# Will this change to a Trainium2 kernel pass its check?

The kernel runs 4 model parts in a row (deberta, vae, musicgen, opt350) on the 8 cores of one Trainium2 chip. It is written with Tile and Bass and kept as a source tree under src/, which a build step joins into one file. The check builds it, runs it in the instruction-level simulator with the race detector on, and compares the outputs with a reference. The source before the change passes.

## The change

~~~diff
--- a/src/common/exchange.py
+++ b/src/common/exchange.py
@@ -35,6 +35,16 @@
                 there = out[64 * rank:64 * rank + 64]
                 self.cc.remote_dma_fused([transfer(there, in_, self.cc.sems[i], **to) for to in every_core(arm)])
         self.cc.wait_inc(self.cc.sems[i], 2 * 2, acquire=[out])
+    def swap(self, i, pieces):
+        for arm in self.arms():
+            rank = arm.logical % 8
+            to = [address(arm, r, 16) for r in (rank, rank ^ 1)]
+            ends = lambda out: [bass.Dst(out, rid=t["routing_id"], pnc=t["pid"], write_sem=self.cc.sems[i].sem) for t in to]
+            moves = [([in_], ends(out)) for out, in_ in pieces(rank % 2)]
+            mask = to[0]["dma_engine_mask"]
+            self.cc.remote_dma_fused([bass.RemoteDMATransfer(dma_engine_mask=mask, pieces=moves, alu_op=bass.HOSTGEN_ALU_COPY)])
+    def swapped(self, i, outs):
+        self.cc.wait_inc(self.cc.sems[i], 2 * 16, acquire=outs)
     def collect(self, i, homes):
         for arm in self.arms():
             rank = arm.logical % 8
--- a/src/deberta/attention.py
+++ b/src/deberta/attention.py
@@ -1,7 +1,6 @@
 from concourse import mybir
 from src.common.gemm import backwards
-from src.deberta.config import HEADS, TOKENS
-from src.deberta.qkv import keep_values, value_pairs
+from src.deberta.config import HALF, HEADS, KB, TOKENS
 ALU, ACT = mybir.AluOpType, mybir.ActivationFunctionType
 LOWEST = -3.0e38
 UNITS = 5 * HEADS
@@ -52,8 +51,6 @@
     def turn(self, u):
         if u < UNITS:
             self.pe.after(self.act, self.at["exp"][u])
-        if u == 0:
-            self.pe.after(self.act, max(self.at.pop(("v", 6)), self.at.pop(("v", 7))))
         if u > 0:
             self.pe.after(self.dve, max(self.at["keep_a"].get(u - 1, 0), self.at["send"].get(u - 4, 0)))
         if u < UNITS:
@@ -75,12 +72,15 @@
         self.pe.after(self.dve, self.at["out"][u])
         ps = self.arena.bank_bf(6)[p0:128, 512:640]
         self.at["turn_out"][u] = self.pe.up(self.nc.tensor.transpose(ps, self.d.mix[:, i, c0:c0 + 128 - p0], self.k.consts.eye[:]))
-    def values(self, i, bank):
-        ps = self.arena.bank(bank)[:, 0:384]
-        for out, lhsT, rhs, start, stop in value_pairs(self.d, i, ps):
-            mm = self.nc.tensor.matmul(out, lhsT, rhs, start=start, stop=stop)
+    def turn_own(self):
+        d = self.d
+        self.pe.after(self.dve, self.at["top"][UNITS - 1])
+        ps = self.arena.bank_bf(0)[:, 0:KB * 2 * HALF].rearrange("p (a h t) -> p a h t", h=2, t=HALF)
+        for a in range(KB):
+            for h in range(2):
+                mm = self.nc.tensor.transpose(ps[:, a, h, :], d.x_own[:, h, 128 * a:128 * a + 128], self.k.consts.eye[0:HALF, 0:HALF])
         self.act.after(self.pe, self.pe.up(mm))
-        self.at["v", bank] = self.act.up(keep_values(self.nc.scalar.copy, self.d, i, ps))
+        self.act.up(self.nc.scalar.copy(d.xoT[:].rearrange("p a (h t) -> p a h t", h=2), ps))
     def keep_a(self, u):
         self.dve.after(self.pe, self.at["turn_out"].get(u - 3, self.at["turn_a"][u]))
         if u > 1:
@@ -130,8 +130,6 @@
             self.negate(n)
         if live(1):
             self.exp(n - 1)
-        if n < 2:
-            self.values(6 + 2 * n, 6 + n)
         if n >= 2:
             self.turn(n - 2)
         if live(3):
@@ -145,6 +143,8 @@
             self.send(n - 5)
         if live(3):
             self.mix(n - 3)
+        if n == UNITS + 1:
+            self.turn_own()
 def attend(k, d, send_early):
     a, psum = Attention(k, d), k.arena.psum
     with k.sections.open("d_attend") as s:
@@ -155,14 +155,13 @@
         s.dve.last(d.mixA, d.mix, d.b, *d.s, *d.pT, *d.win, d.small, psum)
         s.act.last(*d.s, *d.p, *d.pT, d.small, psum)
         s.pool.last(d.small)
-        s.pe.last(*d.qT, *d.kT, *d.p, *d.pT, d.v, d.mix, d.xT, d.w_qkv[2], k.consts.eye, psum)
-        s.act.last(d.v)
+        s.pe.last(*d.qT, *d.kT, *d.p, *d.pT, d.v, d.mix, k.consts.eye, psum)
     send_early()
     with k.sections.open("d_attend_end") as s:
         a.enter(s)
         for n in range(UNITS, UNITS + 5):
             a.tick(n)
         s.dve.last(d.mixB, d.mix, d.b, *d.pT, d.small, psum)
-        s.act.last(d.s[0], d.p[0], *d.pT, d.small, psum)
-        s.pe.last(*d.p, *d.pT, d.v, d.mix, k.consts.eye, psum)
+        s.act.last(d.s[0], d.p[0], *d.pT, d.small, d.xoT, psum)
+        s.pe.last(*d.p, *d.pT, d.v, d.mix, d.x_own, k.consts.eye, psum)
 
--- a/src/deberta/layer.py
+++ b/src/deberta/layer.py
@@ -1,24 +1,29 @@
 from src.common.exchange import Exchange
-from src.deberta import attention, ffn, out, qkv
+from src.deberta import attention, ffn, load, out, qkv
 def project_and_mix(k, d):
-    qkv.project(k, d)
-    qkv.pick_own(k, d)
-    mix_and_swap(k, d)
+    outs = [(d.gotA[:], d.mixA[:]), (d.gotB[64:128], d.mixB[64:128])]
+    keys = [t[:] for t in d.kT]
+    with Exchange(k, [*(out for out, _ in outs), *keys, d.v[:]], 5) as x:
+        load.second(k, d)
+        load.third(k, d)
+        qkv.project(k, d)
+        for i, buffers in enumerate((keys, keys, [d.v[:]])):
+            x.swap(2 + i, lambda p: qkv.places(d, p)[i])
+        for i, buffers in enumerate((keys, keys, [d.v[:]])):
+            x.swapped(2 + i, buffers)
+        load.own_tokens(k, d)
+        incs = []
+        send = lambda: incs.append(x.send(len(incs), *outs[len(incs)], rearrange="R p S t -> S p R t"))
+        attention.attend(k, d, send)
+        send()
+        for i in range(2):
+            x.wait(i, incs[i], outs[i][0])
 def feed_forward(k, d, load_tokens, load_up):
     out.project_out(k, d)
     load_tokens()
     ffn.expand(k, d)
     load_up()
     ffn.contract(k, d)
-def mix_and_swap(k, d):
-    outs = [(d.gotA[:], d.mixA[:]), (d.gotB[64:128], d.mixB[64:128])]
-    with Exchange(k, [out for out, _ in outs], 2) as x:
-        incs = []
-        send = lambda: incs.append(x.send(len(incs), *outs[len(incs)], rearrange="R p S t -> S p R t"))
-        attention.attend(k, d, send)
-        send()
-        for i in range(2):
-            x.wait(i, incs[i], outs[i][0])
 def home(d):
     return d.home[:], lambda rank: d.home[:, rank], d.y0[:]
 def store_output(k, d, only):
--- a/src/deberta/load.py
+++ b/src/deberta/load.py
@@ -1,23 +1,32 @@
 import concourse.bass as bass
-from src.deberta.config import HEADS, TOKENS, WINDOW
+from src.deberta.config import DIM, HEADS, TOKENS, WINDOW
 def first(k, d):
-    x = k.ins["deberta_x"]
-    def tokens(*tiles):
-        for j in tiles:
-            k.stream.load(d.x[j], (d.x[j][:], x[128 * j:128 * j + 128, :]))
+    x = k.ins["deberta_x"][:, :].rearrange("(i q p) c -> p i q c", i=5, q=2)
+    def tokens(*pairs):
+        for i in pairs:
+            k.stream.load(d.x[i], (d.x[i][:], x[:, i]))
     def weight(i, name):
         k.stream.rows(d.w_qkv[i], k.ins["deberta_w_" + name][:, :])
-    tokens(0, 1)
+    tokens(0)
     weight(2, "v")
-    tokens(2, 3)
+    tokens(1, 2)
     weight(1, "k")
-    tokens(4, 5, 6, 7, 8, 9)
+    tokens(3, 4)
     weight(0, "q")
     k.start.load(d.b_rows, *((d.b_rows[i:i + 1, :], k.ins["deberta_b_" + n][:].unsqueeze(0)) for i, n in enumerate("qkv")))
 def second(k, d):
+    k.nc.gpsimd.keepalive_nop([k.nc.gpsimd.lower_ap(d.x[3][:])])
     for h in range(HEADS):
         source = bass.AP(k.ins["deberta_pos_bias"], h * (2 * TOKENS - 1) + 128 - k.parity_g * 128, [[1, 128], [1, WINDOW]])
         k.side.load(d.win[h], (d.win[h][:], source))
+def own_tokens(k, d):
+    x = k.ins["deberta_x"][:, :]
+    def rows(start, span, n):
+        view = x[bass.ds(start, span), :]
+        return bass.AP(view.tensor, view.offset, [[DIM, n], [128 * DIM, 2], [1, DIM]])
+    near = rows(k.rank_g * 16, 144, 16)
+    far = rows(k.rank_g // 2 * 256 + k.rank_g % 2 * 64 + 256, 192, 64)
+    k.side.load(d.x_own, (d.x_own[0:16], near), (d.x_own[16:80], far))
 def third(k, d):
     k.stream.hold(d.win[2][:])
     rows = k.ins["deberta_w_o"][:, :].rearrange("(g c) n -> c g n", c=192)
--- a/src/deberta/plan.py
+++ b/src/deberta/plan.py
@@ -7,8 +7,12 @@
         self.w_up = [at(f"d_w_up{i}", [128, KB, 768], BF, DEBERTA_UP + 9_216 * i) for i in range(4)]
         self.w_down = [at(f"d_w_down{i}", [128, 6, KB * 128], BF, DEBERTA_DOWN + 9_216 * i) for i in range(4)]
         o = DEBERTA_TOKENS
-        self.xT = at("d_xT", [128, KB, TOKENS], BF, o)
-        self.x = [at(f"d_x{i}", [128, KB * 128], BF, o + 15_360 + 1_536 * i) for i in range(10)]
+        self.xT = at("d_xT", [128, KB, QUERIES], BF, o)
+        self.k_own = [at(f"d_k_own{i}", [128, 128 * n], BF, o + 7_680 + 1_024 * i) for i, n in enumerate((4, 1))]
+        self.k2_own = [at("d_k2_own0", [128, 256], BF, o + 8_960), at("d_k2_own1", [64, 128], BF, o + 9_472)]
+        self.v_own = at("d_v_own", [128, 5, 192], BF, o + 9_728)
+        self.x_own = at("d_x_own", [HALF, 2, KB * 128], BF, o + 11_648)
+        self.x = [at(f"d_x{i}", [128, 2, KB * 128], BF, o + 15_360 + 3_072 * i) for i in range(5)]
         self.s = [at(f"d_s{i}", [128, TOKENS], F32, o + 15_360 + 5_120 * i) for i in range(2)]
         self.p = [at(f"d_p{i}", [128, TOKENS], BF, o + 25_600 + 2_560 * i) for i in range(2)]
         o += 30_720
@@ -23,7 +27,6 @@
         self.win = [at(f"d_win{h}", [128, WINDOW], BF, o + 4_608 * h) for h in range(3)]
         o += 13_824
         self.pT = [at(f"d_pT{i}", [128, 10, 128], BF, o + 2_560 * i) for i in range(2)]
-        self.xqT = at("d_xqT", [128, KB, QUERIES], BF, o)
         o += 7_680
         self.mixA = at("d_mixA", [128, 8, HALF], BF, o)
         self.mixB = at("d_mixB", [128, 8, HALF], BF, o + 1_280)
--- a/src/deberta/qkv.py
+++ b/src/deberta/qkv.py
@@ -1,16 +1,8 @@
 import concourse.bass as bass
 from concourse import mybir
 from src.common.gemm import backwards
-from src.deberta.config import DIM, KB, QUERIES, TOKENS
+from src.deberta.config import DIM, KB, QUERIES
 ALU, ACT = mybir.AluOpType, mybir.ActivationFunctionType
-CHUNKS = ((0, 512), (512, 1024), (1024, 1280))
-def value_pairs(d, i, ps):
-    for j in range(2):
-        for a in range(KB):
-            lhsT = d.xT[:, a, 128 * (i + j):128 * (i + j) + 128]
-            yield ps[:, 192 * j:192 * j + 192], lhsT, d.w_qkv[2][:, a, :], a == 0, a == KB - 1
-def keep_values(copy, d, i, ps):
-    return copy(d.v[:, i:i + 2, :], ps.rearrange("p (n c) -> p n c", c=192))
 class Project:
     def __init__(self, k, d, s):
         self.k, self.d, self.s, self.nc = k, d, s, k.nc
@@ -21,8 +13,9 @@
         if i > 3:
             self.pe.after(*self.kept[i - 4])
         ps = self.k.arena.bank_bf(i % 4)[:, 0:DIM].rearrange("p (a t) -> p a t", t=128)
+        pair = d.x[i][:].rearrange("p q c -> p (q c)")
         for b in range(KB):
-            mm = nc.tensor.transpose(ps[:, b, :], d.x[i][:, 128 * b:128 * b + 128], eye[:])
+            mm = nc.tensor.transpose(ps[:, b, :], pair[:, bass.ds(self.k.parity_t * DIM + 128 * b, 128)], eye[:])
         self.pe.up(mm)
         out = d.xT[:, :, 128 * i:128 * i + 128]
         if i % 2:
@@ -34,7 +27,7 @@
     def group(self, width, needs, pairs, keep, engine):
         bank = self.claim(needs)
         ps = self.k.arena.bank(4 + bank)[:, 0:width]
-        for i, (out, lhsT, rhs, start, stop) in enumerate(pairs(ps)):
+        for out, lhsT, rhs, start, stop in pairs(ps):
             mm = self.nc.tensor.matmul(out, lhsT, rhs, start=start, stop=stop)
         engine.after(self.pe, self.pe.up(mm))
         self.busy[bank] = [(engine, engine.up(keep(ps)))]
@@ -53,77 +46,71 @@
             self.pe.after(steps, n)
         self.jobs += 1
         return (self.jobs - 1) % 4
-    def keys(self, chunk):
-        d, (c0, c1) = self.d, CHUNKS[chunk]
-        needs = [self.kept[i] for i in (c1 // 128 - 1, c1 // 128 - 2)]
-        pairs = lambda ps: [(ps, d.w_qkv[1][:, a, 0:128], d.xT[:, a, c0:c1], a == 0, a == KB - 1) for a in range(KB)]
-        keep = lambda ps: self.nc.scalar.activation(d.kT[0][:, c0:c1], ps, ACT.Identity, bias=d.b[:, 1:2])
-        self.group(c1 - c0, needs, pairs, keep, self.act)
-    def keys_of_head_2(self):
+    def tiles(self, i0, i1):
+        return slice(128 * i0, 128 * i1), [self.kept[i] for i in range(max(i0, i1 - 2), i1)]
+    def keys(self, i0, i1, out):
+        d, (cols, needs) = self.d, self.tiles(i0, i1)
+        pairs = lambda ps: [(ps, d.w_qkv[1][:, a, 0:128], d.xT[:, a, cols], a == 0, a == KB - 1) for a in range(KB)]
+        keep = lambda ps: self.nc.scalar.activation(out[:], ps, ACT.Identity, bias=d.b[:, 1:2])
+        self.group(128 * (i1 - i0), needs, pairs, keep, self.act)
+    def keys_of_head_2(self, out, *parts):
         d, nc, w = self.d, self.nc, self.d.w_qkv[1][:, :, 128:192]
-        for chunks in ((0, 1), (2,)):
-            banks = [self.claim([self.kept[i] for i in (6, 7, 8, 9)]) for _ in chunks]
-            outs = [self.k.arena.bank(4 + b)[64 * (c % 2):64 * (c % 2) + 64, 0:CHUNKS[c][1] - CHUNKS[c][0]] for b, c in zip(banks, chunks)]
-            for a in range(KB):
-                for ps, c in zip(outs, chunks):
-                    mm = nc.tensor.matmul(ps, w[:, a, :], d.xT[:, a, CHUNKS[c][0]:CHUNKS[c][1]], start=a == 0, stop=a == KB - 1)
-            self.act.after(self.pe, self.pe.up(mm))
-            for bank, ps, c in zip(banks, outs, chunks):
-                rows = slice(64 * (c % 2), 64 * (c % 2) + 64)
-                keep = nc.scalar.activation(d.kT[1][rows, CHUNKS[c][0]:CHUNKS[c][1]], ps, ACT.Identity, bias=d.b[rows, 4:5])
-                self.busy[bank] = [(self.act, self.act.up(keep))]
-    def values(self, i):
-        keep = lambda ps: keep_values(self.nc.vector.tensor_copy, self.d, i, ps)
-        self.group(384, [self.kept[i], self.kept[i + 1]], lambda ps: value_pairs(self.d, i, ps), keep, self.dve)
-    def queries(self, half, c0, c1, needs):
+        banks = [self.claim(self.tiles(*part)[1]) for part in parts]
+        rows = [slice(64 * h, 64 * h + 64) for h in range(len(parts))]
+        outs = [self.k.arena.bank(4 + b)[r, 0:128 * (i1 - i0)] for b, r, (i0, i1) in zip(banks, rows, parts)]
+        for a in range(KB):
+            for ps, part in zip(outs, parts):
+                mm = nc.tensor.matmul(ps, w[:, a, :], d.xT[:, a, self.tiles(*part)[0]], start=a == 0, stop=a == KB - 1)
+        self.act.after(self.pe, self.pe.up(mm))
+        for bank, ps, r in zip(banks, outs, rows):
+            keep = nc.scalar.activation(out[r], ps, ACT.Identity, bias=d.b[r, 4:5])
+            self.busy[bank] = [(self.act, self.act.up(keep))]
+    def values(self, *tiles):
+        d, n = self.d, len(tiles)
+        pairs = lambda ps: [(ps[:, 192 * j:192 * j + 192], d.xT[:, a, 128 * i:128 * i + 128], d.w_qkv[2][:, a, :], a == 0, a == KB - 1)
+                            for j, i in enumerate(tiles) for a in range(KB)]
+        keep = lambda ps: self.nc.vector.tensor_copy(d.v_own[:, tiles[0]:tiles[0] + n, :], ps.rearrange("p (n c) -> p n c", c=192))
+        self.group(192 * n, [self.kept[i] for i in tiles], pairs, keep, self.dve)
+    def queries(self, half, c0, c1):
         d, parts = self.d, ((0, 128),) if half == 0 else ((0, 64), (64, 128))
         width = 128 if half == 0 else 64
         w = d.w_qkv[0][:, :, 128 * half:128 * half + width]
-        pairs = lambda ps: [(ps[p0:p1], w[:, a, :], d.xqT[:, a, c0:c1], a == 0, a == KB - 1) for a in range(KB) for p0, p1 in parts]
+        pairs = lambda ps: [(ps[p0:p1], w[:, a, :], d.xT[:, a, c0:c1], a == 0, a == KB - 1) for a in range(KB) for p0, p1 in parts]
         keep = lambda ps: self.nc.vector.tensor_scalar(
             backwards(d.qT[half][:, c0:c1]), ps.rearrange("p (n t) -> p n t", t=128), d.b[:, 3 * half:3 * half + 1], 0.125, ALU.add, ALU.mult)
-        self.group(c1 - c0, needs, pairs, keep, self.dve)
-    def pick(self):
-        d, part = self.d, [self.d.xT[:].ap[0][0], 128]
-        view = d.xT[:, :, bass.ds(self.k.parity_v * 128, TOKENS - 128)]
-        source = bass.AP(view.tensor, view.offset, [part, [TOKENS, KB], [256, 5], [1, 128]])
-        self.dve.up(self.nc.vector.tensor_copy(d.xqT[:].rearrange("p a (i q) -> p a i q", q=128), source))
-        return [(self.dve, self.dve.n)]
+        self.group(c1 - c0, [], pairs, keep, self.dve)
 def project(k, d):
     with k.sections.open("d_project") as s:
-        p = Project(k, d, s)
+        p, part = Project(k, d, s), k.arena.part
         p.turn(0)
         p.turn(1)
-        p.values(0)
+        p.values(0, 1)
         p.turn(2)
         p.turn(3)
         p.biases()
+        p.keys(0, 4, d.k_own[0])
+        p.keys_of_head_2(d.k2_own[0], (0, 2), (2, 4))
+        s.act.last(d.k_own[0], d.k2_own[0])
         p.turn(4)
-        p.values(2)
-        p.turn(5)
-        p.keys(0)
-        for i in (6, 7, 8, 9):
-            p.turn(i)
-        p.keys(1)
-        for steps, n in (p.kept[i] for i in (7, 9)):
-            p.dve.after(steps, n)
-        p.dve.after(p.dve)
-        picked = p.pick()
-        p.keys_of_head_2()
+        s.dve.last(part(0))
+        p.keys(4, 5, d.k_own[1])
+        p.keys_of_head_2(d.k2_own[1], (4, 5))
+        s.act.last(d.k_own[1], d.k2_own[1], d.xT, d.b, part(0), part(3), part(6))
+        p.values(2, 3)
         p.values(4)
-        p.keys(2)
-        for half in range(2):
-            p.queries(half, 0, 384, picked)
-            p.queries(half, 384, QUERIES, picked)
-        s.pe.last(*d.x, d.xT, d.xqT, *d.w_qkv, k.arena.psum, k.consts.eye)
-        s.pe.last(d.b_rows)
-        s.act.last(d.xT, *d.kT, k.arena.psum, d.b)
-        s.dve.last(d.xT, d.xqT, d.v, *d.qT, d.b, k.arena.psum)
-def pick_own(k, d):
-    part = [d.xT[:].ap[0][0], 128]
-    own = d.xoT[:].rearrange("p a (h t) -> p a h t", h=2)
-    for start, span, n, at in ((k.rank_g * 16, 144, 16, 0), (k.rank_g // 2 * 256 + k.rank_g % 2 * 64 + 256, 192, 64, 16)):
-        view = d.xT[:, :, bass.ds(start, span)]
-        source = bass.AP(view.tensor, view.offset, [part, [TOKENS, KB], [128, 2], [1, n]])
-        k.nc.gpsimd.tensor_copy(own[:, :, :, at:at + n], source)
+        s.dve.last(d.v_own)
+        p.queries(0, 0, 384)
+        p.queries(0, 384, QUERIES)
+        s.dve.last(d.qT[0])
+        p.queries(1, 0, 384)
+        p.queries(1, 384, QUERIES)
+        s.pe.last(*d.x, d.xT, *d.w_qkv, k.consts.eye, d.b_rows, *k.arena.parts)
+        s.dve.last(d.xT, d.qT[1], d.b, part(3), part(6))
+def places(d, p):
+    at = lambda i: slice(128 * (2 * i + p), 128 * (2 * i + p) + 128)
+    low, high = slice(0, 64), slice(64, 128)
+    first = [(d.kT[0][:, at(i)], d.k_own[0][:, 128 * i:128 * i + 128]) for i in range(4)]
+    first += [(d.kT[1][r, at(i)], d.k2_own[0][r, 128 * (i % 2):128 * (i % 2) + 128]) for i, r in enumerate((low, low, high, high))]
+    second = [(d.kT[0][:, at(4)], d.k_own[1][:]), (d.kT[1][low, at(4)], d.k2_own[1][:])]
+    return first, second, [(d.v[:, 2 * i + p, :], d.v_own[:, i, :]) for i in range(5)]
 
--- a/src/schedule.py
+++ b/src/schedule.py
@@ -37,7 +37,7 @@
         self.start = Stream(tc, self.nc.scalar, "start", 2)
         self.side = Stream(tc, self.nc.gpsimd, "side", 4)
     def read_index(self):
-        self.parity_v = self.nc.vector.partition_id() % 2
+        self.parity_t = self.nc.tensor.partition_id() % 2
         self.rank_g = self.nc.gpsimd.partition_id()
         self.parity_g = self.rank_g % 2
 def params(k, stream, layer, prefix, names, slot):
@@ -82,20 +82,17 @@
         k = Kernel(tc, ins, outs, stack)
         nc = k.nc
         d, e, m, o = DebertaPlan(k.arena), VaePlan(k.arena), MusicgenPlan(k.arena), OptPlan(k.arena)
-        k.read_index()
         k.consts.load_eye(k.start)
         deberta_load.first(k, d)
         keep_warm(k, 4, 8, k.consts.ones)
+        k.read_index()
         tables.load(k, tables.LN_EXP)
-        nc.gpsimd.keepalive_nop([nc.gpsimd.lower_ap(d.x[6][:])])
-        deberta_load.second(k, d)
-        deberta_load.third(k, d)
         k.dp = params(k, k.side, "d", "deberta_", DEBERTA_VECTORS, 0)
+        deberta.project_and_mix(k, d)
         k.consts.load_rest(k.stream)
         k.vp = params(k, k.stream, "v", "vae_", VAE_VECTORS, 1)
         k.mp = params(k, k.stream, "m", "musicgen_", MUSICGEN_VECTORS, 2)
         k.op = params(k, k.stream, "o", "opt350_", OPT_VECTORS, 3)
-        deberta.project_and_mix(k, d)
         k.stream.hold(d.gotA[:])
         k.stream.hold(d.gotB[64:128])
         vae.load(k, e, "c1", "c2", *"kvqo")
~~~

## Review

How does Exchange allocate, signal and wait on its semaphores, since the change adds swap and swapped to it with counts of 2 * 16 per semaphore?

~~~text
$ cat -n src/common/exchange.py | sed -n '1,80p'
1	from concourse import bass, mybir
2	from concourse.libnrt import PhysicalAddress, get_dma_mask_from_physical, logical_to_physical_core_id
3	GROUPS = [list(range(8))]
4	NODES = 256
5	BY_SENDER = "R p c -> S p R c"
6	class Exchange:
7	    def __init__(self, k, outs, sems):
8	        self.k = k
9	        self.collective = k.tc.collective(replica_groups=GROUPS, shared_outs=outs, sems=sems)
10	    def __enter__(self):
11	        self.cc = self.collective.__enter__()
12	        return self
13	    def __exit__(self, *error):
14	        return self.collective.__exit__(*error)
15	    def send(self, i, out, in_, **pattern):
16	        return self.cc.remote_dma_broadcast_einops(out, in_, remote_sem=self.cc.sems[i], **pattern)
17	    def wait(self, i, inc, out, hold=False):
18	        self.cc.wait_inc(self.cc.sems[i], inc, acquire=[out], block_collective=hold)
19	    def gather(self, i, out, in_, pattern=BY_SENDER, hold=False):
20	        self.wait(i, self.send(i, out, in_, repeat=pattern), out, hold)
21	    def scatter(self, i, out, in_, pattern, **sizes):
22	        self.wait(i, self.send(i, out, in_, rearrange=pattern, sizes=sizes or None), out)
23	    def arms(self):
24	        return self.k.tc.SwitchCoreId([mybir.EngineType.Pool], n=NODES)
25	    def gather_each(self, i, out, in_):
26	        for arm in self.arms():
27	            rank = arm.logical % 8
28	            self.cc.remote_dma_fused([transfer(out(rank), in_, self.cc.sems[i + rank], **to) for to in every_core(arm)])
29	        for r in range(8):
30	            self.cc.wait_inc(self.cc.sems[i + r], 2, acquire=[out(r)])
31	    def hand_over(self, i, out, in_):
32	        for arm in self.arms():
33	            rank = arm.logical % 8
34	            if rank < 2:
35	                there = out[64 * rank:64 * rank + 64]
36	                self.cc.remote_dma_fused([transfer(there, in_, self.cc.sems[i], **to) for to in every_core(arm)])
37	        self.cc.wait_inc(self.cc.sems[i], 2 * 2, acquire=[out])
38	    def collect(self, i, homes):
39	        for arm in self.arms():
40	            rank = arm.logical % 8
41	            for j, (_, slot, source) in enumerate(homes):
42	                self.cc.remote_dma(slot(rank), source, remote_sem=self.cc.sems[i + j], **address(arm, 0, 16))
43	            if rank == 0:
44	                for j, (buffer, _, _) in enumerate(homes):
45	                    self.cc.wait_inc(self.cc.sems[i + j], 4 * 16 + 4 * 8, acquire=[buffer])
46	def address(arm, rank, engines, taken=0):
47	    to = logical_to_physical_core_id(arm.logical - arm.logical % 8 + rank, arm.node_id_4, trn_type="TRN2")
48	    pa = PhysicalAddress.from_phys(to, node_id=arm.node_id_4)
49	    free = get_dma_mask_from_physical(arm.pa.phys, to) & ~taken
50	    mine = [e for e in range(16) if free >> e & 1][:engines]
51	    return dict(pid=pa.pnc, routing_id=pa.rid, dma_engine_mask=sum(1 << e for e in mine))
52	def transfer(out, in_, sem, pid, routing_id, dma_engine_mask):
53	    to = bass.Dst(out, rid=routing_id, pnc=pid, write_sem=sem.sem)
54	    return bass.RemoteDMATransfer(dma_engine_mask=dma_engine_mask, srcs=[in_], dsts=[to], alu_op=bass.HOSTGEN_ALU_COPY)
55	def every_core(arm):
56	    taken, keywords, near = 0, {}, arm.logical % 8 < 4
57	    for rank in sorted(range(8), key=lambda r: (r < 4) == near):
58	        keywords[rank] = address(arm, rank, 2, taken)
59	        taken |= keywords[rank]["dma_engine_mask"]
60	    assert taken == 0xFFFF
61	    return [keywords[rank] for rank in range(8)]
~~~

The printed Exchange passes a number of semaphores to tc.collective and uses those in self.cc.sems, and collect counts 16 or 8 increments per sender; these lines did not show how the semaphores are cleared. Two hazards are the increments of a multi-piece transfer and the ordering of outbound reads. Where does lib define RemoteDMATransfer, its pieces and the fused call?

~~~text
$ grep -rnE 'class RemoteDMATransfer|pieces: |pieces=|def remote_dma_fused|def collective\(|class Collective|class .*Collective' lib/concourse/
(library or docs, not printed)
~~~

The hit at lib/concourse/tile.py line 1141 is the wrapper that swap calls. What does each write_sem among a transfer's destinations gain in it?

~~~text
$ cat -n lib/concourse/tile.py | sed -n '1141,1220p'
(library or docs, not printed)
~~~

Each write_sem among a transfer's incremented destinations gains one per engine in its mask. Further hazards are the shrinking of d_xT, the release of arena.part and an overlap at DEBERTA_TOKENS. How does schedule.py order holds and loads?

~~~text
$ cat -n src/schedule.py | sed -n '1,80p'
1	from contextlib import ExitStack
2	from src.common import tables
3	from src.common.arena import Arena
4	from src.common.consts import Consts
5	from src.common.map import PARAMS
6	from src.common.params import Params
7	from src.common.section import Sections
8	from src.common.stream import Stream
9	from src.common.warm import keep_warm
10	from src.deberta import layer as deberta
11	from src.deberta import load as deberta_load
12	from src.deberta import turn_back
13	from src.deberta.config import VECTORS as DEBERTA_VECTORS
14	from src.deberta.plan import Plan as DebertaPlan
15	from src.musicgen import memory
16	from src.musicgen import layer as musicgen
17	from src.musicgen import output as musicgen_output
18	from src.musicgen.config import VECTORS as MUSICGEN_VECTORS
19	from src.musicgen.plan import Plan as MusicgenPlan
20	from src.opt350 import attention as opt_attention
21	from src.opt350 import layer as opt350
22	from src.opt350.config import VECTORS as OPT_VECTORS
23	from src.opt350.plan import Plan as OptPlan
24	from src.vae import edges
25	from src.vae import layer as vae
26	from src.vae import output as vae_output
27	from src.vae.config import VECTORS as VAE_VECTORS
28	from src.vae.plan import Plan as VaePlan
29	class Kernel:
30	    def __init__(self, tc, ins, outs, stack):
31	        self.tc, self.nc, self.ins, self.outs = tc, tc.nc, ins, outs
32	        self.arena = Arena(tc, stack)
33	        self.consts = Consts(self.nc, self.arena, 0)
34	        self.sections = Sections(tc, self.nc, self.arena.psum)
35	        self.stream = Stream(tc, self.nc.sync, "stream", 12)
36	        self.gentle = Stream(tc, self.nc.sync, "gentle", 2)
37	        self.start = Stream(tc, self.nc.scalar, "start", 2)
38	        self.side = Stream(tc, self.nc.gpsimd, "side", 4)
39	    def read_index(self):
40	        self.parity_v = self.nc.vector.partition_id() % 2
41	        self.rank_g = self.nc.gpsimd.partition_id()
42	        self.parity_g = self.rank_g % 2
43	def params(k, stream, layer, prefix, names, slot):
44	    vectors = [(n, k.ins[prefix + n] if n != "time" else k.ins[prefix + n][0, :]) for n in names]
45	    return Params(k, layer, vectors, PARAMS + 512 * slot, stream)
46	def between(k, m, o):
47	    musicgen.load(k, m, "down")
48	def beside_vae(k, d, e, m, o):
49	    def first():
50	        k.consts.cast()
51	        for p in (k.vp, k.mp, k.op):
52	            p.turn(7)
53	        turn_back.run(k, d)
54	        k.stream.hold(e.norms[0].got[:])
55	        opt350.load(k, o, "k_past")
56	    def second():
57	        memory.keys_and_values(k, m)
58	        k.stream.hold(e.norms[1].got[:])
59	        opt350.load(k, o, "v_past")
60	    def third():
61	        k.stream.hold(e.got_x[:])
62	        musicgen.load(k, m, "co")
63	        opt350.load(k, o, "up")
64	    return first, second, third
65	def beside_musicgen(k, d, m, o, only):
66	    def first():
67	        opt_attention.turn_keys(k, o, 0)
68	    def second():
69	        opt_attention.turn_keys(k, o, 1)
70	        k.stream.hold(m.got[1][:])
71	        deberta.store_output(k, d, only)
72	    def third():
73	        k.stream.hold(m.got_tail[:])
74	        opt350.load(k, o, "down")
75	    return first, second, third
76	def last_stores(k, m, e, only):
77	    vae_output.store_output(k, e, only)
78	    musicgen_output.store(k, m)
79	def run(tc, ins, outs):
80	    with ExitStack() as stack:
~~~

Which tiles share bytes with the new k_own, k2_own, v_own and x_own of the change in plan.py?

~~~text
$ cat -n src/deberta/plan.py | sed -n '1,60p'
1	from src.common.arena import BF, F32
2	from src.common.map import DEBERTA_DOWN, DEBERTA_TOKENS, DEBERTA_UP, VAE_WORK
3	from src.deberta.config import HALF, HB, KB, MINE, QUERIES, TOKENS, WINDOW
4	class Plan:
5	    def __init__(self, arena):
6	        at = arena.place
7	        self.w_up = [at(f"d_w_up{i}", [128, KB, 768], BF, DEBERTA_UP + 9_216 * i) for i in range(4)]
8	        self.w_down = [at(f"d_w_down{i}", [128, 6, KB * 128], BF, DEBERTA_DOWN + 9_216 * i) for i in range(4)]
9	        o = DEBERTA_TOKENS
10	        self.xT = at("d_xT", [128, KB, TOKENS], BF, o)
11	        self.x = [at(f"d_x{i}", [128, KB * 128], BF, o + 15_360 + 1_536 * i) for i in range(10)]
12	        self.s = [at(f"d_s{i}", [128, TOKENS], F32, o + 15_360 + 5_120 * i) for i in range(2)]
13	        self.p = [at(f"d_p{i}", [128, TOKENS], BF, o + 25_600 + 2_560 * i) for i in range(2)]
14	        o += 30_720
15	        self.w_qkv = [at(f"d_w_{n}", [128, KB, 192], BF, o + 2_304 * i) for i, n in enumerate("qkv")]
16	        o += 6_912
17	        self.kT = [at(f"d_kT{i}", [128, TOKENS], BF, o + 2_560 * i) for i in range(2)]
18	        o += 5_120
19	        self.qT = [at(f"d_qT{i}", [128, QUERIES], BF, o + 1_280 * i) for i in range(2)]
20	        self.v = at("d_v", [128, TOKENS // 128, 192], BF, o + 2_560)
21	        self.mix = at("d_mix", [128, 5, 192], BF, o + 6_400)
22	        o += 8_320
23	        self.win = [at(f"d_win{h}", [128, WINDOW], BF, o + 4_608 * h) for h in range(3)]
24	        o += 13_824
25	        self.pT = [at(f"d_pT{i}", [128, 10, 128], BF, o + 2_560 * i) for i in range(2)]
26	        self.xqT = at("d_xqT", [128, KB, QUERIES], BF, o)
27	        o += 7_680
28	        self.mixA = at("d_mixA", [128, 8, HALF], BF, o)
29	        self.mixB = at("d_mixB", [128, 8, HALF], BF, o + 1_280)
30	        self.gotA = at("d_gotA", [128, 8, HALF], BF, o + 2_560)
31	        self.gotB = at("d_gotB", [128, 8, HALF], BF, o + 3_840)
32	        o += 5_120
33	        self.small = at("d_small", [128, 15, 4], F32, o)
34	        self.b_rows = at("d_b_rows", [3, 192], BF, o + 256)
35	        self.b = at("d_b", [128, 6], F32, o + 640)
36	        o += 672
37	        self.w_oA = at("d_w_oA", [128, 4, KB * 128], BF, o)
38	        self.w_oB = at("d_w_oB", [128, 2, KB * 128], BF, o + 6_144)
39	        o += 9_216
40	        self.xoT = at("d_xoT", [128, KB, MINE], BF, o)
41	        self.end = o + 1_920
42	        o = DEBERTA_TOKENS
43	        self.z = at("d_z", [128, KB, MINE], F32, o)
44	        self.work = at("d_work", [128, KB, MINE], F32, o + 3_840)
45	        self.x1 = at("d_x1", [128, KB, MINE], F32, o + 7_680)
46	        self.x1b = [at(f"d_x1b{b}", [128, MINE], BF, o + 13_440 + 320 * b) for b in range(KB)]
47	        o += 15_360
48	        self.sq = at("d_sq", [128, KB, MINE], BF, o + 10_240)
49	        self.zb = at("d_zb", [128, KB, MINE], BF, o + 12_160)
50	        self.hid = at("d_hid", [128, HB, MINE], BF, o)
51	        self.stat = at("d_stat", [128, MINE], F32, DEBERTA_TOKENS + 11_520)
52	        self.y0T = at("d_y0T", [128, 4, MINE], BF, o + 8_320)
53	        self.y0T_rest = at("d_y0T_rest", [128, KB - 4, MINE], BF, o + 9_600)
54	        self.y0 = at("d_y0", [HALF, 2, KB * 128], BF, o)
55	        self.home = at("d_home", [HALF, 8, 2, KB * 128], BF, VAE_WORK)
~~~

From plan.py lines 9 to 14 and the new offsets: the own tiles end at 11,648 plus x_own of 3,072, below 15,360. How does the arena place and alias tiles, and what is a part?

~~~text
$ cat -n src/common/arena.py | sed -n '1,60p'
1	from bisect import bisect
2	from concourse import mybir
3	BF, F32 = mybir.dt.bfloat16, mybir.dt.float32
4	SIZE = 212_800
5	BANK = 512
6	PARTS = (0, 3, 6)
7	class Psum:
8	    def __init__(self):
9	        self.touched = []
10	class Arena:
11	    def __init__(self, tc, stack):
12	        self.nc = tc.nc
13	        self.base = -(-self.nc.sbuf_base // 64) * 64
14	        slack = self.base - self.nc.sbuf_base
15	        stack.enter_context(self.nc.sbuf_tensor("arena", [128, SIZE + slack], mybir.dt.uint8))
16	        ends = (*PARTS[1:], 8)
17	        self.parts = [stack.enter_context(self.nc.psum_tensor(f"psum{a}", [128, (b - a) * BANK], F32)) for a, b in zip(PARTS, ends)]
18	        self.psum = Psum()
19	    def place(self, name, shape, dtype, offset):
20	        width = mybir.dt.size(dtype) if hasattr(mybir.dt, "size") else {BF: 2, F32: 4}[dtype]
21	        for n in shape[1:]:
22	            width *= n
23	        assert offset % 32 == 0 and 0 <= offset and offset + width <= SIZE, (name, offset, width)
24	        return self.nc.alloc_sbuf_tensor_at(name, shape, dtype, offset=self.base + offset)
25	    def part(self, i):
26	        return self.parts[bisect(PARTS, i) - 1]
27	    def bank(self, i, n=1):
28	        assert self.part(i) is self.part(i + n - 1), (i, n)
29	        at = i - PARTS[bisect(PARTS, i) - 1]
30	        if self.part(i) not in self.psum.touched:
31	            self.psum.touched.append(self.part(i))
32	        return self.part(i)[:, at * BANK:(at + n) * BANK]
33	    def bank_bf(self, i, n=1):
34	        return self.bank(i, n).bitcast(BF)
~~~

How do sections enter, count steps, and declare last accesses to Tile?

~~~text
$ cat -n src/common/section.py | sed -n '1,80p'
1	from src.common.arena import Psum
2	ENGINES = ("tensor", "scalar", "vector", "gpsimd", "sync")
3	class Steps:
4	    def __init__(self, engine, sem, done):
5	        self.engine, self.sem, self.done, self.n = engine, sem, done, 0
6	    def up(self, inst, by=1):
7	        inst.then_inc(self.sem, by)
8	        self.n += by
9	        return self.n
10	    def after(self, other, n=None):
11	        if n != 0:
12	            self.engine.wait_ge(other.sem, other.n if n is None else n)
13	    def last(self, *tensors):
14	        assert self.n, "nothing counted yet"
15	        whole = lambda t: t if isinstance(t, Psum) or hasattr(t, "space") and hasattr(t, "ap") and not hasattr(t, "alloc_name") else t[:]
16	        self.done.setdefault((self.sem, self.n), []).extend(map(whole, tensors))
17	class Sections:
18	    def __init__(self, tc, nc, psum, sets=2):
19	        self.tc, self.nc, self.psum, self.turn = tc, nc, psum, 0
20	        self.sets = [{e: tc.alloc_semaphore(f"step_{e}_{i}") for e in ENGINES[:4]} for i in range(sets)]
21	        self.dma = {}
22	    def open(self, name, dma=()):
23	        sems = self.sets[self.turn % len(self.sets)]
24	        self.turn += 1
25	        for d in dma:
26	            if d not in self.dma:
27	                self.dma[d] = self.tc.alloc_semaphore(f"dma_{d}")
28	        return Section(self, name, sems, {d: self.dma[d] for d in dma})
29	class Section:
30	    def __init__(self, owner, name, sems, dma):
31	        self.done, self.psum = {}, owner.psum
32	        self.guard = owner.tc.tile_critical(name=name, done=self.done)
33	        nc = owner.nc
34	        self.pe, self.act, self.dve, self.pool = (Steps(getattr(nc, e), sems[e], self.done) for e in ENGINES[:4])
35	        self.dma = {d: Steps(nc.sync, sem, self.done) for d, sem in dma.items()}
36	    def __enter__(self):
37	        self.guard.__enter__()
38	        self.psum.touched.clear()
39	        return self
40	    def __exit__(self, *error):
41	        parts = [t[:] for t in self.psum.touched]
42	        for listed in self.done.values():
43	            listed[:] = [x for t in listed for x in (parts if isinstance(t, Psum) else [t])]
44	        return self.guard.__exit__(*error)
~~~

The change replaces part of Project. In the unchanged source, how do turn, biases, claim and kept order the transposes, the PSUM banks and the biases of PE, ACT and DVE?

~~~text
$ cat -n src/deberta/qkv.py | sed -n '1,80p'
1	import concourse.bass as bass
2	from concourse import mybir
3	from src.common.gemm import backwards
4	from src.deberta.config import DIM, KB, QUERIES, TOKENS
5	ALU, ACT = mybir.AluOpType, mybir.ActivationFunctionType
6	CHUNKS = ((0, 512), (512, 1024), (1024, 1280))
7	def value_pairs(d, i, ps):
8	    for j in range(2):
9	        for a in range(KB):
10	            lhsT = d.xT[:, a, 128 * (i + j):128 * (i + j) + 128]
11	            yield ps[:, 192 * j:192 * j + 192], lhsT, d.w_qkv[2][:, a, :], a == 0, a == KB - 1
12	def keep_values(copy, d, i, ps):
13	    return copy(d.v[:, i:i + 2, :], ps.rearrange("p (n c) -> p n c", c=192))
14	class Project:
15	    def __init__(self, k, d, s):
16	        self.k, self.d, self.s, self.nc = k, d, s, k.nc
17	        self.pe, self.act, self.dve = s.pe, s.act, s.dve
18	        self.kept, self.busy, self.jobs = {}, {}, 0
19	    def turn(self, i):
20	        nc, d, eye = self.nc, self.d, self.k.consts.eye
21	        if i > 3:
22	            self.pe.after(*self.kept[i - 4])
23	        ps = self.k.arena.bank_bf(i % 4)[:, 0:DIM].rearrange("p (a t) -> p a t", t=128)
24	        for b in range(KB):
25	            mm = nc.tensor.transpose(ps[:, b, :], d.x[i][:, 128 * b:128 * b + 128], eye[:])
26	        self.pe.up(mm)
27	        out = d.xT[:, :, 128 * i:128 * i + 128]
28	        if i % 2:
29	            self.act.after(self.pe)
30	            self.kept[i] = self.act, self.act.up(nc.scalar.copy(out, ps))
31	        else:
32	            self.dve.after(self.pe)
33	            self.kept[i] = self.dve, self.dve.up(nc.vector.tensor_copy(out, ps))
34	    def group(self, width, needs, pairs, keep, engine):
35	        bank = self.claim(needs)
36	        ps = self.k.arena.bank(4 + bank)[:, 0:width]
37	        for i, (out, lhsT, rhs, start, stop) in enumerate(pairs(ps)):
38	            mm = self.nc.tensor.matmul(out, lhsT, rhs, start=start, stop=stop)
39	        engine.after(self.pe, self.pe.up(mm))
40	        self.busy[bank] = [(engine, engine.up(keep(ps)))]
41	    def biases(self):
42	        nc, d, eye = self.nc, self.d, self.k.consts.eye
43	        ps = self.k.arena.bank_bf(7)
44	        for at, rows, c0, c1 in ((0, slice(0, 128), 0, 128), (4, slice(0, 64), 128, 192), (8, slice(64, 128), 128, 192)):
45	            mm = nc.tensor.transpose(ps[rows, at:at + 3], d.b_rows[:, c0:c1], eye[0:3, 0:3])
46	        self.dve.after(self.pe, self.pe.up(mm))
47	        for at, rows, c0 in ((0, slice(0, 128), 0), (4, slice(0, 64), 3), (8, slice(64, 128), 3)):
48	            self.dve.up(nc.vector.tensor_copy(d.b[rows, c0:c0 + 3], ps[rows, at:at + 3]))
49	        self.act.after(self.dve)
50	        self.busy[3] = [(self.dve, self.dve.n)]
51	    def claim(self, needs):
52	        for steps, n in [*needs, *self.busy.get(self.jobs % 4, ())]:
53	            self.pe.after(steps, n)
54	        self.jobs += 1
55	        return (self.jobs - 1) % 4
56	    def keys(self, chunk):
57	        d, (c0, c1) = self.d, CHUNKS[chunk]
58	        needs = [self.kept[i] for i in (c1 // 128 - 1, c1 // 128 - 2)]
59	        pairs = lambda ps: [(ps, d.w_qkv[1][:, a, 0:128], d.xT[:, a, c0:c1], a == 0, a == KB - 1) for a in range(KB)]
60	        keep = lambda ps: self.nc.scalar.activation(d.kT[0][:, c0:c1], ps, ACT.Identity, bias=d.b[:, 1:2])
61	        self.group(c1 - c0, needs, pairs, keep, self.act)
62	    def keys_of_head_2(self):
63	        d, nc, w = self.d, self.nc, self.d.w_qkv[1][:, :, 128:192]
64	        for chunks in ((0, 1), (2,)):
65	            banks = [self.claim([self.kept[i] for i in (6, 7, 8, 9)]) for _ in chunks]
66	            outs = [self.k.arena.bank(4 + b)[64 * (c % 2):64 * (c % 2) + 64, 0:CHUNKS[c][1] - CHUNKS[c][0]] for b, c in zip(banks, chunks)]
67	            for a in range(KB):
68	                for ps, c in zip(outs, chunks):
69	                    mm = nc.tensor.matmul(ps, w[:, a, :], d.xT[:, a, CHUNKS[c][0]:CHUNKS[c][1]], start=a == 0, stop=a == KB - 1)
70	            self.act.after(self.pe, self.pe.up(mm))
71	            for bank, ps, c in zip(banks, outs, chunks):
72	                rows = slice(64 * (c % 2), 64 * (c % 2) + 64)
73	                keep = nc.scalar.activation(d.kT[1][rows, CHUNKS[c][0]:CHUNKS[c][1]], ps, ACT.Identity, bias=d.b[rows, 4:5])
74	                self.busy[bank] = [(self.act, self.act.up(keep))]
75	    def values(self, i):
76	        keep = lambda ps: keep_values(self.nc.vector.tensor_copy, self.d, i, ps)
77	        self.group(384, [self.kept[i], self.kept[i + 1]], lambda ps: value_pairs(self.d, i, ps), keep, self.dve)
78	    def queries(self, half, c0, c1, needs):
79	        d, parts = self.d, ((0, 128),) if half == 0 else ((0, 64), (64, 128))
80	        width = 128 if half == 0 else 64
~~~

The change drops values from the attention ticks and adds turn_own on bank 0. Which steps write and read bank 0 around tick UNITS + 1, and what orders them?

~~~text
$ cat -n src/deberta/attention.py | sed -n '1,80p'
1	from concourse import mybir
2	from src.common.gemm import backwards
3	from src.deberta.config import HEADS, TOKENS
4	from src.deberta.qkv import keep_values, value_pairs
5	ALU, ACT = mybir.AluOpType, mybir.ActivationFunctionType
6	LOWEST = -3.0e38
7	UNITS = 5 * HEADS
8	EARLY = 4
9	STEPS = ("score", "top", "neg", "exp", "turn_a", "turn_b", "keep_a", "keep_b", "mix", "inv", "out", "turn_out", "send")
10	class Attention:
11	    def __init__(self, k, d):
12	        self.k, self.d, self.nc, self.arena = k, d, k.nc, k.arena
13	        self.at = {name: {} for name in STEPS}
14	    def enter(self, s):
15	        self.pe, self.act, self.dve, self.pool = s.pe, s.act, s.dve, s.pool
16	        self.at = {name: dict.fromkeys(steps, 0) for name, steps in self.at.items()}
17	    def scores(self, u):
18	        return self.arena.bank(3 * (u % 2), 3)
19	    def score(self, u):
20	        h, i = divmod(u, 5)
21	        qT, kT = self.d.qT[h // 2], self.d.kT[h // 2]
22	        if u > 1:
23	            self.pe.after(self.dve, self.at["top"][u - 2])
24	        if u > 5:
25	            self.pe.after(self.dve, self.at["out"][u - 6])
26	        for j, (c0, c1) in enumerate(((0, 512), (512, 1024), (1024, 1280))):
27	            p0 = 64 * (j % 2 if h == 2 else h)
28	            q = qT[p0:p0 + 64, 128 * i:128 * i + 128]
29	            mm = self.nc.tensor.matmul(self.scores(u)[:, c0:c1], q, kT[p0:p0 + 64, c0:c1], start=True, stop=True)
30	        self.at["score"][u] = self.pe.up(mm)
31	    def top(self, u):
32	        d, (h, i) = self.d, divmod(u, 5)
33	        self.dve.after(self.pe, self.at["mix"][u - 4] if u > 3 else self.at["score"][u])
34	        if u > 1:
35	            self.dve.after(self.act, self.at["exp"][u - 2])
36	        win = d.win[h][:, 1024 - 256 * i:1024 - 256 * i + TOKENS]
37	        self.at["top"][u] = self.dve.up(self.nc.vector.tensor_tensor_reduce(
38	            d.s[u % 2][:], self.scores(u)[:, 0:TOKENS], win, 1.0, LOWEST, ALU.add, ALU.max, d.small[:, u, 0:1]))
39	    def negate(self, u):
40	        small = self.d.small
41	        self.pool.after(self.dve, self.at["top"][u])
42	        self.at["neg"][u] = self.pool.up(self.nc.gpsimd.tensor_scalar(small[:, u, 1:2], small[:, u, 0:1], -1.0, None, ALU.mult))
43	    def exp(self, u):
44	        d = self.d
45	        self.act.after(self.pool, self.at["neg"][u])
46	        if u > 1:
47	            self.act.after(self.pe, self.at["turn_b"][u - 2])
48	        self.at["exp"][u] = self.act.up(self.nc.scalar.activation(
49	            d.p[u % 2][:], d.s[u % 2][:], ACT.Exp, bias=d.small[:, u, 1:2], accum_out=d.small[:, u, 2:3]))
50	    def turned(self, bank, n):
51	        return self.arena.bank_bf(bank)[:, 0:128 * n].rearrange("p (a t) -> p a t", t=128)
52	    def turn(self, u):
53	        if u < UNITS:
54	            self.pe.after(self.act, self.at["exp"][u])
55	        if u == 0:
56	            self.pe.after(self.act, max(self.at.pop(("v", 6)), self.at.pop(("v", 7))))
57	        if u > 0:
58	            self.pe.after(self.dve, max(self.at["keep_a"].get(u - 1, 0), self.at["send"].get(u - 4, 0)))
59	        if u < UNITS:
60	            self.turn_blocks(u, "turn_a", self.turned(6, EARLY), 0)
61	        if u >= 8:
62	            self.turn_out(u - 3)
63	        if u < UNITS:
64	            if u > 0:
65	                self.pe.after(self.act, self.at["keep_b"][u - 1])
66	            self.turn_blocks(u, "turn_b", self.turned(7, 10 - EARLY), EARLY)
67	    def turn_blocks(self, u, name, ps, first):
68	        for r in range(ps.shape[1]):
69	            block = self.d.p[u % 2][:, 128 * (first + r):128 * (first + r) + 128]
70	            mm = self.nc.tensor.transpose(ps[:, r, :], block, self.k.consts.eye[:])
71	        self.at[name][u] = self.pe.up(mm)
72	    def turn_out(self, u):
73	        h, i = divmod(u, 5)
74	        c0, p0 = (0, 0) if h == 1 else (128, 64)
75	        self.pe.after(self.dve, self.at["out"][u])
76	        ps = self.arena.bank_bf(6)[p0:128, 512:640]
77	        self.at["turn_out"][u] = self.pe.up(self.nc.tensor.transpose(ps, self.d.mix[:, i, c0:c0 + 128 - p0], self.k.consts.eye[:]))
78	    def values(self, i, bank):
79	        ps = self.arena.bank(bank)[:, 0:384]
80	        for out, lhsT, rhs, start, stop in value_pairs(self.d, i, ps):
~~~

In which order do the ticks run score, exp, turn, mix and send, and what does the section d_attend declare last?

~~~text
$ cat -n src/deberta/attention.py | sed -n '81,160p'
81	            mm = self.nc.tensor.matmul(out, lhsT, rhs, start=start, stop=stop)
82	        self.act.after(self.pe, self.pe.up(mm))
83	        self.at["v", bank] = self.act.up(keep_values(self.nc.scalar.copy, self.d, i, ps))
84	    def keep_a(self, u):
85	        self.dve.after(self.pe, self.at["turn_out"].get(u - 3, self.at["turn_a"][u]))
86	        if u > 1:
87	            self.dve.after(self.pe, self.at["mix"][u - 2])
88	        self.at["keep_a"][u] = self.dve.up(self.nc.vector.tensor_copy(self.d.pT[u % 2][:, 0:EARLY, :], self.turned(6, EARLY)))
89	    def keep_b(self, u):
90	        self.act.after(self.pe, self.at["turn_b"][u])
91	        if u > 1:
92	            self.act.after(self.pe, self.at["mix"][u - 2])
93	        self.at["keep_b"][u] = self.act.up(self.nc.scalar.copy(self.d.pT[u % 2][:, EARLY:10, :], self.turned(7, 10 - EARLY)))
94	    def mix(self, u):
95	        d, h = self.d, u // 5
96	        self.pe.after(self.dve, self.at["keep_a"][u])
97	        self.pe.after(self.act, self.at["keep_b"][u])
98	        if u > 3:
99	            self.pe.after(self.dve, self.at["out"][u - 4])
100	        for r in range(10):
101	            mm = self.nc.tensor.matmul(self.mixed(u), d.pT[u % 2][:, r, :], d.v[:, r, 64 * h:64 * h + 64], start=r == 0, stop=r == 9)
102	        self.at["mix"][u] = self.pe.up(mm)
103	    def mixed(self, u):
104	        return self.scores(u)[:, TOKENS:TOKENS + 64]
105	    def invert(self, u):
106	        small = self.d.small
107	        self.dve.after(self.act, self.at["exp"][u])
108	        self.at["inv"][u] = self.dve.up(self.nc.vector.reciprocal(small[:, u, 3:4], small[:, u, 2:3]))
109	    def out(self, u):
110	        d, (h, i) = self.d, divmod(u, 5)
111	        inv = d.small[:, u, 3:4]
112	        self.dve.after(self.pe, self.at["mix"][u])
113	        self.dve.after(self.dve, self.at["inv"][u])
114	        self.at["out"][u] = self.dve.up(self.nc.vector.tensor_scalar(d.mix[:, i, 64 * h:64 * h + 64], self.mixed(u), inv, None, ALU.mult))
115	    def send(self, u):
116	        h, i = divmod(u, 5)
117	        rows = slice(0, 128) if h == 1 else slice(64, 128)
118	        ps = backwards(self.arena.bank_bf(6)[rows, 512:640])
119	        to = (self.d.mixA if h == 1 else self.d.mixB)[rows]
120	        to, q = (to[:, :, 0:16], 16) if i == 0 else (to[:, 2 * i - 2:2 * i, 16:80], 64)
121	        self.dve.after(self.pe, self.at["turn_out"][u])
122	        bias = self.d.b[rows, 2:3] if h == 1 else self.d.b[rows, 5:6]
123	        self.at["send"][u] = self.dve.up(self.nc.vector.tensor_scalar(to, ps.rearrange("p (s q) -> p s q", q=q), bias, None, ALU.add))
124	    def tick(self, n):
125	        live = lambda back: 0 <= n - back < UNITS
126	        if live(-1):
127	            self.score(n + 1)
128	        if live(0):
129	            self.top(n)
130	            self.negate(n)
131	        if live(1):
132	            self.exp(n - 1)
133	        if n < 2:
134	            self.values(6 + 2 * n, 6 + n)
135	        if n >= 2:
136	            self.turn(n - 2)
137	        if live(3):
138	            self.invert(n - 3)
139	        if live(4):
140	            self.out(n - 4)
141	        if live(2):
142	            self.keep_a(n - 2)
143	            self.keep_b(n - 2)
144	        if live(5) and n >= 10:
145	            self.send(n - 5)
146	        if live(3):
147	            self.mix(n - 3)
148	def attend(k, d, send_early):
149	    a, psum = Attention(k, d), k.arena.psum
150	    with k.sections.open("d_attend") as s:
151	        a.enter(s)
152	        a.score(0)
153	        for n in range(UNITS):
154	            a.tick(n)
155	        s.dve.last(d.mixA, d.mix, d.b, *d.s, *d.pT, *d.win, d.small, psum)
156	        s.act.last(*d.s, *d.p, *d.pT, d.small, psum)
157	        s.pool.last(d.small)
158	        s.pe.last(*d.qT, *d.kT, *d.p, *d.pT, d.v, d.mix, d.xT, d.w_qkv[2], k.consts.eye, psum)
159	        s.act.last(d.v)
160	    send_early()
~~~

arena.py places its SBUF tensors by hand at byte offsets, sections declare last steps, and the attention listings show the bank use. The entry barrier wait rides on the first send, now inside per-core arms: is it consumed once or per arm?

~~~text
$ grep -rnE '_entry_barrier_wait_once|_barrier_waited|_waited|barrier_wait.*arm|SwitchCoreId.*(barrier|arm)' lib/concourse/tile.py
(library or docs, not printed)
~~~

Lines 1416 to 1426 of tile.py key the barrier wait by site, so arms are handled separately. After swap in arms, do the broadcast sends outside the arms wait a second time for the entry barrier?

~~~text
$ cat -n lib/concourse/tile.py | sed -n '1392,1450p'
(library or docs, not printed)
~~~

The last lines showed that the entry barrier wait is added once per basic block, so once in every arm and again after the join; nothing printed shows that the repeated wait blocks. The point of two waits acquiring kT stays open. Does the check on the changed kernel pass?

## Verdict

1. The change projects each core's five tiles of its own parity and swaps keys and values with the neighbour core; before, each core projected ten tiles.
2. Memory: in plan.py the own tiles occupy 7,680 to 11,648 and x_own 11,648 to 14,720, below x at 15,360. arena.py line 24 places them by hand at those offsets.
3. Banks: PE reaches kept[4] before the queries, and that DVE step follows the bias copies. turn_own writes bank 0 after top(14) in the previous section; its DVE last value lists the touched parts. mixed(14) lies in bank 2.
4. Layout: score reads kT[1] rows 64 to 127 for tokens 512 to 1023; places fills the high rows for exactly pairs 2 and 3. x_own rows match the old xoT order.
5. Counts: tile.py lines 1156 and 1157 give each write_sem of a transfer's incremented destinations one increment per engine; two senders of 16 give 32. Each swap has its own slot.
6. Entry barrier: tile.py lines 1416 to 1429 add the wait per arm.
7. Open: the double acquire of kT, and the increments of several pieces in one transfer. These weigh most; each is likely harmless.

Forecast: passes.

## The check

~~~text
tile_stack_deberta_vae_musicgen_opt350.py: 48 modules, 2037 lines
Relative error of output 0 in the simulator: 2.821e-03
Relative error of output 1 in the simulator: 3.840e-03
Relative error of output 2 in the simulator: 4.702e-03
Relative error of output 3 in the simulator: 8.836e-03
1 passed
~~~

## What the pass rests on

The check passed, with relative errors from 2.821e-03 to 8.836e-03 and no race or unwritten read reported. This patch asks whether the attention reads of d_kT0 and d_kT1 rest on the acquire lists of the first two swapped waits. Counts, slots and sends stay as they are.

The swapped waits in src/deberta/layer.py acquire the key tiles for swap slots 2 and 3, so Attention.score reads kT after the transfers of the core itself and of its neighbour have arrived. The patch names d.v in the acquire list of all three waits, so the key arrivals are no longer tied to kT. PE can then issue score(0) once its queries are kept, while the second key swap is likely still in flight, and read bytes of d_kT0 that no transfer has written.

~~~diff
--- a/src/deberta/layer.py
+++ b/src/deberta/layer.py
@@ -10,7 +10,7 @@
         for i, buffers in enumerate((keys, keys, [d.v[:]])):
             x.swap(2 + i, lambda p: qkv.places(d, p)[i])
         for i, buffers in enumerate((keys, keys, [d.v[:]])):
-            x.swapped(2 + i, buffers)
+            x.swapped(2 + i, [d.v[:]])
         load.own_tokens(k, d)
         incs = []
         send = lambda: incs.append(x.send(len(incs), *outs[len(incs)], rearrange="R p S t -> S p R t"))
~~~

The build likely succeeds and the simulator stops with a bad read: a matmul of the section d_attend reads uninitialized bytes of d_kT0. A RaceCondition on d_kT0 is the less likely form.

~~~text
tile_stack_deberta_vae_musicgen_opt350.py: 48 modules, 2037 lines
E   concourse.bass_interp.WorkerFailure: Worker process crashed during simulation: 1 (exit code 1), 2 (exit code 1), 3 (exit code 1), 4 (exit code 1), 5 (exit code 1), 6 (exit code 1), 7 (exit code 1), 8 (exit code 1)
E   Worker 1 raised RuntimeError: Attempt to read data for sbuf tensor timed_kernel/d_kT0_129 (id: 40) accessed memory that's uninitialized [len(self.mem_ids) = 211]
E   caused by RuntimeError: in instruction I-1401: OpDebugInfo(OpDebugInfoData { op_name: None, tensorizer_id: None, filename: Some("tile_stack_deberta_vae_musicgen_opt350.py"), lineno: Some(568), bass_funcname: Some("deberta_attention__Attention.score"), kernel_name: Some("test_tile_stack_deberta_vae_musicgen_opt350:timed_kernel"), 
E   (The other workers' errors are in this exception's `raised`, and on stderr.)
1 failed
~~~

## Why

In the changed src/deberta/layer.py, x.swap sends the keys into d.kT on slots 2 and 3 and the values into d.v on slot 4. Each x.swapped passes the tiles of its swap to wait_inc as acquire=, with a count of 2 * 16, before attention.attend is traced. This version passed. With d.v[:] named in all three waits and the sends and counts unchanged, worker 1 stopped in Attention.score on an uninitialized read of d_kT0. The runs do not separate slot 2 from slot 3, nor test the counts, the d.v wait or the entry barrier. In the exchange that project_and_mix runs, directly or through mix_and_swap, the waits of the source before the change and of the version that passed name the buffers that the transfers fill; the version whose waits left out d.kT failed.

Read before the verdict: src/common/exchange.py:1-80, lib/concourse/tile.py:1141-1220, src/schedule.py:1-80, src/deberta/plan.py:1-60, src/common/arena.py:1-60, src/common/section.py:1-80, src/deberta/qkv.py:1-80, src/deberta/attention.py:1-80, src/deberta/attention.py:81-160, lib/concourse/tile.py:1392-1450.
